# Will this change to a Trainium2 kernel pass its check?

The kernel runs 3 model parts in a row (swinl, fnetl, tinyllama) on the 8 cores of one Trainium2 chip. It is written with Tile and Bass and kept as a source tree under src/, which a build step joins into one file. The check builds it, runs it in the instruction-level simulator with the race detector on, and compares the outputs with a reference. The source before the change passes.

## The change

~~~diff
--- a/src/schedule.py
+++ b/src/schedule.py
@@ -29,6 +29,9 @@
         tinyllama(k)
         k.close(done, stores.arrivals(k))
     stores.run(k, outs)
+def marker(k, name, *after):
+    i = k.n_mark = getattr(k, "n_mark", -1) + 1
+    k.exchange.send("mk_" + name, k.t["mk_got"][:, :, 2 * i : 2 * i + 2].rearrange("p r c -> p r c"), k.t["mk"][:, :], *after, repeat="R p c -> S p R c")
 def hot(k, name="w_up1"):
     return k.t[name][:].rearrange("p k c -> p (k c)")[:, :512]
 def start(k):
@@ -43,6 +46,9 @@
         tiny_loads.stream_down(k),
     ):
         k.stream.add(loads)
+    nc.gpsimd.remote_dma_hostgen_rebase()
+    k.at["mk"] = k.pool.mark(nc.gpsimd.memset(k.t["mk"][:], 0.0))
+    marker(k, "start", k.at["mk"])
     nc.scalar.preload_act_table(ACT.Exp)
     swinl_loads.small(k)
     k.stream.until("w_k1")
@@ -59,11 +65,12 @@
     warm(k, 8, 7, t["ident"], 128)
     consts.reversal(k)
     k.at["v_ones"] = k.pool.mark(nc.gpsimd.memset(t["v"][:, :, :, 32:33], 1.0))
-    nc.gpsimd.remote_dma_hostgen_rebase()
     ln_in.transposed(k)
     consts.windows(k)
     consts.small(k, fnetl_config.EPS)
     k.rank_pool = nc.gpsimd.partition_id()
+    marker(k, "w_k1", k.at["w_k1"])
+    marker(k, "w_v1", k.at["w_v1"])
 def second_loads(k):
     k.sp.wait(k.at["s2"])
     k.stream.until("w_dn1")
@@ -74,8 +81,14 @@
     attention.run(k, lambda: second_loads(k))
     k.exchange.send("x_got", k.t["x_got"][:], k.t["x_own"][:], k.at["x_own"], rearrange="R (S b) f -> S (R b) f")
     nc.scalar.preload_act_table(ACT.Gelu_apprx_tanh)
+    marker(k, "w_o", k.at["w_o"])
+    marker(k, "w_dn1", k.at["w_dn1"])
     fnetl_loads.channels(k, "sin_d", k.pool_side, k.rank_pool)
     k.stream.pieces(4, k.at["mix_got2_sent"], k.at["x_got_sent"])
+    marker(k, "cos_d", k.at["cos_d"])
+    marker(k, "sin_d", k.at["sin_d"])
+    marker(k, "sin_t", k.at["sin_t"])
+    marker(k, "w_up2", k.at["w_up2"])
     consts.one_hot(k, 7)
     tables.spread(k, 2)
     consts.mean8(k, 3)
@@ -102,6 +115,7 @@
     warm(k, 8, 7, hot(k))
     mlp.up(k, "c", (4, 5, 6))
     mlp.down_channels(k, (0, 1, 7))
+    marker(k, "w_dn2", k.at["w_dn2"])
     fourier.begin(k)
     mlp.up(k, "d", (4, 5, 6))
     tables.transpose(k, (0, 1, 7))
@@ -158,6 +172,7 @@
     inputs.scale(k, 6)
     for i in range(3):
         mlp.reduce(k, i, k.at["z"])
+    marker(k, "w_up3_3", k.at["w_up33"])
 def tinyllama(k):
     gate_up.matmuls(k, range(4))
     inputs.rows(k, 2)
@@ -166,6 +181,7 @@
     gate_up.matmuls(k, range(4, 8))
     fnetl_mlp.down(k, 1, 0, 6, (k.act, k.act))
     fnetl_mlp.send(k, 1)
+    marker(k, "w_dn3", k.at["w_dn3_3"])
     mlp.finish_d(k, k.at["y0c0"], k.at["y0c1"])
     mlp.send_rows(k, k.at["y0c1"], k.at["y0d"])
     mlp.up(k, "e", (2, 3, 6))
--- a/src/tinyllama/plan.py
+++ b/src/tinyllama/plan.py
@@ -9,6 +9,8 @@
     ("rms_own", "w_dft", 32320, [128, 2], F32),
     ("rms", "w_dft", 32352, [128, 2], F32),
     ("square", "w_dft", 32384, [128, 128], BF16),
+    ("mk_got", "x2", 16384, [1, 8, 32], BF16),
+    ("mk", "const", 7520, [1, 2], BF16),
     ("zT", "w_dft", 17408, [128, 8, 128], BF16),
     ("hT3", "w_dft", 0, [128, 16, 128], BF16),
     ("th", "w_dft", 4096, [128, 704], F32),
~~~

## Review

The diff adds marker sends through k.exchange.send and moves remote_dma_hostgen_rebase in src/schedule.py. What order of loads, sends and phases surrounds the first hunks in that file?

~~~text
$ cat -n src/schedule.py | sed -n '1,80p'
1	from src import stores
2	from src.common import consts
3	from src.common.kernel import Kernel
4	from src.common.types import ACT
5	from src.common.warm import warm
6	from src.fnetl import config as fnetl_config
7	from src.fnetl import fourier
8	from src.fnetl import loads as fnetl_loads
9	from src.fnetl import mlp as fnetl_mlp
10	from src.fnetl import plan as fnetl_plan
11	from src.fnetl import tables, tokens
12	from src.swinl import attention, ln_in, ln_mid
13	from src.swinl import loads as swinl_loads
14	from src.swinl import mix, mlp, oproj
15	from src.swinl import plan as swinl_plan
16	from src.tinyllama import down, gate_up, inputs
17	from src.tinyllama import loads as tiny_loads
18	from src.tinyllama import plan as tiny_plan
19	def run(tc, ins, outs):
20	    k = Kernel(tc, ins)
21	    k.put_dram(swinl_plan.DRAM)
22	    for plan in (consts.PLAN, swinl_plan.PLAN, fnetl_plan.PLAN, tiny_plan.PLAN):
23	        k.put(plan)
24	    done = {}
25	    with tc.tile_critical(name="stack", done=done):
26	        start(k)
27	        swinl(k)
28	        fnetl(k)
29	        tinyllama(k)
30	        k.close(done, stores.arrivals(k))
31	    stores.run(k, outs)
32	def hot(k, name="w_up1"):
33	    return k.t[name][:].rearrange("p k c -> p (k c)")[:, :512]
34	def start(k):
35	    nc, t = k.nc, k.t
36	    for loads in (
37	        swinl_loads.stream(k),
38	        swinl_loads.stream_out(k),
39	        swinl_loads.stream_mlp(k),
40	        fnetl_loads.stream_tables(k),
41	        fnetl_loads.stream(k),
42	        tiny_loads.stream_gate_up(k),
43	        tiny_loads.stream_down(k),
44	    ):
45	        k.stream.add(loads)
46	    nc.scalar.preload_act_table(ACT.Exp)
47	    swinl_loads.small(k)
48	    k.stream.until("w_k1")
49	    swinl_loads.tables(k, k.sp_side, 1, 2)
50	    swinl_loads.small_late(k)
51	    fnetl_loads.small(k)
52	    tiny_loads.small(k)
53	    k.stream.until("w_v1")
54	    consts.first(k)
55	    k.pe.wait(k.at["ident"])
56	    warm(k, 46, 7, t["ident"], 128)
57	    ln_in.normalize(k)
58	    ln_in.columns(k)
59	    warm(k, 8, 7, t["ident"], 128)
60	    consts.reversal(k)
61	    k.at["v_ones"] = k.pool.mark(nc.gpsimd.memset(t["v"][:, :, :, 32:33], 1.0))
62	    nc.gpsimd.remote_dma_hostgen_rebase()
63	    ln_in.transposed(k)
64	    consts.windows(k)
65	    consts.small(k, fnetl_config.EPS)
66	    k.rank_pool = nc.gpsimd.partition_id()
67	def second_loads(k):
68	    k.sp.wait(k.at["s2"])
69	    k.stream.until("w_dn1")
70	    swinl_loads.block(k, k.rank_pool, k.at["s2"])
71	    fnetl_loads.channels(k, "cos_d", k.pool_side, k.rank_pool)
72	def swinl(k):
73	    nc = k.nc
74	    attention.run(k, lambda: second_loads(k))
75	    k.exchange.send("x_got", k.t["x_got"][:], k.t["x_own"][:], k.at["x_own"], rearrange="R (S b) f -> S (R b) f")
76	    nc.scalar.preload_act_table(ACT.Gelu_apprx_tanh)
77	    fnetl_loads.channels(k, "sin_d", k.pool_side, k.rank_pool)
78	    k.stream.pieces(4, k.at["mix_got2_sent"], k.at["x_got_sent"])
79	    consts.one_hot(k, 7)
80	    tables.spread(k, 2)
~~~

The lines show start() as printed: the rebase at line 62 and loads before it; they also show the x_got send at line 75 through k.exchange. The marker calls use the same k.exchange.send, so what does src/common/exchange.py do with the queue and semaphores?

~~~text
$ cat -n src/common/exchange.py | sed -n '1,60p'
1	class Exchange:
2	    def __init__(self, k):
3	        self.k, self.n = k, 0
4	    def send(self, name, dst, src, *after, **form):
5	        k, tc = self.k, self.k.tc
6	        got, sent = tc.alloc_semaphore(f"got_{self.n}", fresh=True), tc.alloc_semaphore(f"sent_{self.n}")
7	        self.n += 1
8	        k.pool.wait(*after)
9	        i = k.nc.gpsimd.remote_dma_broadcast_einops(dst, src, remote_sem=got, local_sem=sent, **form)
10	        k.at[name] = got, i.ins.remote_sem_inc()
11	        k.at[name + "_sent"] = sent, k.nc.gpsimd.remote_dma_broadcast_local_sem_inc
12	        k.sent.append(k.at[name + "_sent"])
~~~

The diff passes k.at entries to marker and uses k.pool.mark. How does the Kernel class set up the engines, the exchange and the memory, and what does close wait for?

~~~text
$ cat -n src/common/kernel.py | sed -n '1,80p'
1	from src.common.arena import Arena
2	from src.common.exchange import Exchange
3	from src.common.lanes import Lane
4	from src.common.stream import Side, Stream
5	class Kernel:
6	    def __init__(self, tc, ins):
7	        self.tc, self.nc, self.ins = tc, tc.nc, ins
8	        nc = tc.nc
9	        self.pe, self.act, self.dve = Lane(tc, nc.tensor, "pe"), Lane(tc, nc.scalar, "act"), Lane(tc, nc.vector, "dve")
10	        self.pool, self.sp = Lane(tc, nc.gpsimd, "pool"), Lane(tc, nc.sync, "sp")
11	        self.arena = Arena(nc)
12	        self.t, self.dram, self.at, self.sent = {}, {}, {}, []
13	        self.bank_free = {b: () for b in range(8)}
14	        self.stream, self.exchange = Stream(self), Exchange(self)
15	        self.act_side, self.pool_side, self.sp_side = Side(self, self.act, "aside"), Side(self, self.pool, "pside"), Side(self, self.sp, "sside")
16	    def put(self, plan):
17	        for name, zone, offset, shape, dtype in plan:
18	            self.t[name] = self.arena.put(name, zone, offset, shape, dtype)
19	    def put_dram(self, plan):
20	        for name, shape, dtype in plan:
21	            self.dram[name] = self.nc.dram_tensor(name, list(shape), dtype)
22	    def take(self, *banks):
23	        for b in banks:
24	            self.pe.wait(*self.bank_free[b])
25	    def give(self, marks, *banks):
26	        for b in banks:
27	            self.bank_free[b] = tuple(marks)
28	    def close(self, done, early):
29	        for sem, n in self.sent:
30	            self.pool.wait((sem, n))
31	        self.pool.mark(self.nc.gpsimd.memset(self.t["tiny"][:, 2:3], 0.0))
32	        early = dict(early)
33	        for name in list(early):
34	            for other in self.arena.aliases(name) if name in self.t else ():
35	                early.setdefault(other, early[name])
36	        rest = [self.arena.psum[:]] + [t[:] for n, t in self.t.items() if n not in early]
37	        for lane in (self.pe, self.act, self.dve, self.pool):
38	            done[lane.sem, lane.n] = list(rest)
39	        for name, marks in early.items():
40	            for sem, n in marks:
41	                done.setdefault((sem, n), []).append(self.t[name][:] if name in self.t else self.dram[name][:, :])
~~~

Exchange lines 4-12 showed that each send takes two semaphores, waits on the Pool lane, and adds to k.sent, which close at kernel.py lines 29-30 waits out. Where are the sends, and any broadcast, rebase or local count used in src?

~~~text
$ grep -rnE 'exchange\.send|_sent|remote_dma|_got|sem_inc|alloc_semaphore' src
src/swinl/mix.py:13:    k.exchange.send(f"mix_got{m}", t["mix_got"][:, m], t["mix"][:, m], k.at[f"mix{m}"], rearrange="R (S b) i c -> S (R b) i c")
src/swinl/mix.py:17:    k.pe.wait(k.at[f"mix_got{m}"])
src/swinl/mix.py:20:        inst = nc.tensor.transpose(pt[:, i, :], t["mix_got"][:, m, i, :], t["ident"][:])
src/swinl/ln_mid.py:50:        k.exchange.send(f"h2{batch}g{i}", out, src[:, lo:hi, :].rearrange("p k c -> p (k c)"), ready, *after, repeat="R p c -> S p R c")
src/swinl/ln_mid.py:60:    k.exchange.send("x1o", t["x1o"][:], t["x1c"][80:128, :], k.at["x1c0"], k.at["x1c1"], rearrange="R (a b) (S c) -> S (R b) a c", sizes={"a": 3, "S": 8})
src/swinl/mlp.py:60:            k.exchange.send(f"redc{j // 2}", dst, src, done[-2:], rearrange="R (S b) f -> S (R b) f")
src/swinl/mlp.py:63:    k.exchange.send(f"redd{i}", k.t["reds"][16 * g : 16 * g + 16, :], k.t["partd"][:, i, :], *after, reduce="R (S b) f -> S b f", op=OP.add)
src/swinl/mlp.py:66:    k.dve.wait(k.at["x1b"], *(k.at[f"redd{i}_sent"] for i in range(3)), *after)
src/swinl/mlp.py:71:    k.exchange.send(f"rede{i}", dst, src, k.at[f"parte{i}"], rearrange="R (S b) f -> S (R b) f")
src/swinl/mlp.py:102:    k.exchange.send("y0e", k.t["y0ge"][:], k.t["y0"][:32, :], *after, repeat="R (g b) c -> S (R b) g c", sizes={"g": 2})
src/swinl/plan.py:31:    ("mix_got", "w_l3", 17984, [128, 3, 2, 128], BF16),
src/swinl/plan.py:34:    ("x_got", "w_l3", 21056, [128, 768], BF16),
src/swinl/oproj.py:23:    k.pe.wait(k.at["x_got"])
src/swinl/oproj.py:25:        nc.tensor.matmul(k.arena.bank(n)[:, :384], lhsT=t["ident"][:], rhs=t["x_got"][:, 384 * n : 384 * n + 384], start=False, stop=False)
src/schedule.py:62:    nc.gpsimd.remote_dma_hostgen_rebase()
src/schedule.py:75:    k.exchange.send("x_got", k.t["x_got"][:], k.t["x_own"][:], k.at["x_own"], rearrange="R (S b) f -> S (R b) f")
src/schedule.py:78:    k.stream.pieces(4, k.at["mix_got2_sent"], k.at["x_got_sent"])
src/schedule.py:100:    k.stream.pieces(2, k.at["h2cg"], k.at["x1_1"], *(k.at[f"mix_got{m}_sent"] for m in range(3)))
src/schedule.py:153:    k.stream.until("w_dn3_3", k.at["z_sent"])
src/common/stream.py:7:        self.ring = [k.tc.alloc_semaphore(f"load_{i}") for i in range(RING + HEAD)]
src/common/stream.py:42:        sem = self.k.tc.alloc_semaphore(f"{self.name}_{self.n}")
src/common/lanes.py:3:        self.e, self.sem, self.n, self.seen = engine, tc.alloc_semaphore(f"{name}_lane"), 0, {}
src/common/exchange.py:6:        got, sent = tc.alloc_semaphore(f"got_{self.n}", fresh=True), tc.alloc_semaphore(f"sent_{self.n}")
src/common/exchange.py:9:        i = k.nc.gpsimd.remote_dma_broadcast_einops(dst, src, remote_sem=got, local_sem=sent, **form)
src/common/exchange.py:10:        k.at[name] = got, i.ins.remote_sem_inc()
src/common/exchange.py:11:        k.at[name + "_sent"] = sent, k.nc.gpsimd.remote_dma_broadcast_local_sem_inc
src/common/exchange.py:12:        k.sent.append(k.at[name + "_sent"])
src/common/gather.py:8:    got, sent = k.tc.alloc_semaphore(f"{name}_got", fresh=True), k.tc.alloc_semaphore(f"{name}_sent")
src/common/gather.py:20:                g.remote_dma(dst, src, remote_sem=got, local_sem=sent, pid=pid, routing_id=rid, dma_engine_mask=mask)
src/common/gather.py:21:            g.sem_inc(got, total)
src/common/gather.py:23:            g.sem_inc(sent, n * (16 - engines))
src/tinyllama/down.py:31:        k.exchange.send(f"red3_{n}", t["red3"][:, c], t["part3"][32:, c], done, rearrange="R (S b) f -> S (R b) f")
src/tinyllama/down.py:47:    k.exchange.send("y2g", t["y2g"][32:], t["y2"][:], done, repeat="R (n b) f -> S (R b) n f", sizes={"n": 4})
src/tinyllama/inputs.py:52:    k.exchange.send("rms", t["rms"][:], own[:16, :], m, repeat="R b f -> S (R b) f")
src/fnetl/tokens.py:85:    k.exchange.send(name, t["xT"][:, a], t["xTo"][:, a, :], done, repeat="R p f -> S p R f")
src/fnetl/tokens.py:88:    k.exchange.send(f"y1g{a}", dst, k.t["y1o"][:, a, :], k.at[f"y1o{a}"], *after, repeat="R (h b) c -> S (R b) h c", sizes={"h": 8})
src/fnetl/mlp.py:33:        lane.wait(last[n], k.at[f"yf{a}_sent"])
src/fnetl/mlp.py:39:    k.exchange.send(f"red2_{a}", t["red2"][:, a, :], t["part2"][:, a, :], k.at[f"part2_{a}"], *after, rearrange="R (S b) f -> S (R b) f")
src/fnetl/fourier.py:35:    k.exchange.send("xrow", k.t["xrow"][:], k.t["xs"][:], k.at["xs"], rearrange="R (S b) a c -> S b a R c")
src/fnetl/fourier.py:59:        lane.wait(k.at[f"yf_mm{a}_{n}"], k.at["x1o_sent"])
(41 lines in all)
~~~

The diff places mk_got in zone x2 at 16384 and mk in zone const at 7520. Which lines of src define zones x2 and const and lay tensors in them?

~~~text
$ grep -rnE '"x2"|"const"|x2:' src
src/swinl/plan.py:11:    ("colb", "const", 1152, [128, 48], BF16),
src/swinl/plan.py:12:    ("rows", "const", 1248, [6, 128], BF16),
src/swinl/plan.py:13:    ("cols", "const", 1504, [128, 60], F32),
src/swinl/plan.py:14:    ("b_o", "const", 1760, [1, 768], BF16),
src/swinl/plan.py:15:    ("b_dn1", "const", 3296, [1, 768], BF16),
src/swinl/plan.py:16:    ("st1", "const", 4832, [128, 2, 12], F32),
src/swinl/plan.py:17:    ("mv1", "const", 4928, [128, 2, 4], F32),
src/swinl/plan.py:18:    ("mx", "const", 4960, [128, 6, 4], F32),
src/swinl/plan.py:19:    ("rs", "const", 5056, [128, 3, 8], F32),
src/swinl/plan.py:20:    ("st2", "const", 5152, [128, 12], F32),
src/swinl/plan.py:21:    ("mv2", "const", 5216, [128, 4], F32),
src/swinl/plan.py:36:    ("x1", "x2", 0, [128, 768], F32),
src/swinl/plan.py:37:    ("xn2", "x2", 3072, [128, 768], BF16),
src/swinl/plan.py:38:    ("y0", "x2", 4608, [128, 768], BF16),
src/swinl/plan.py:39:    ("h2c", "x2", 6144, [128, 6, 48], BF16),
src/swinl/plan.py:40:    ("h2d", "x2", 6720, [128, 6, 48], BF16),
src/swinl/plan.py:41:    ("h2e", "x2", 7296, [128, 6, 32], BF16),
src/swinl/plan.py:52:    ("hide", "x2", 21856, [128, 3, 2, 128], BF16),
src/common/arena.py:3:    "const": 7680,
src/common/arena.py:11:    "x2": 27488,
src/common/consts.py:3:    ("ident", "const", 0, [128, 128], BF16),
src/common/consts.py:4:    ("wsel", "const", 256, [128, 256], BF16),
src/common/consts.py:5:    ("wsel12", "const", 5344, [96, 84], BF16),
src/common/consts.py:6:    ("eighth", "x2", 16128, [128, 128], BF16),
src/common/consts.py:7:    ("flip", "const", 768, [128, 32], BF16),
src/common/consts.py:8:    ("ones", "const", 832, [1, 128], BF16),
src/common/consts.py:9:    ("neg_half", "const", 1088, [128, 2], F32),
src/common/consts.py:10:    ("tiny", "const", 1120, [128, 8], F32),
src/common/consts.py:11:    ("ones_f", "const", 6112, [1, 128], F32),
src/common/consts.py:12:    ("eps_row", "const", 6624, [1, 4], F32),
src/common/consts.py:13:    ("mean8", "const", 6656, [128, 128], F32),
src/common/consts.py:14:    ("dev8", "const", 5600, [128, 128], F32),
src/common/consts.py:15:    ("mod16", "x2", 16896, [16, 128], BF16),
src/common/consts.py:16:    ("mod12", "x2", 17152, [12, 96], BF16),
src/common/consts.py:17:    ("blk8", "x2", 17408, [8, 128], BF16),
src/tinyllama/plan.py:6:    ("g_rows", "const", 7168, [16, 128], BF16),
src/tinyllama/plan.py:7:    ("g_col", "const", 7424, [128, 16], F32),
src/tinyllama/plan.py:8:    ("ms", "const", 7488, [128, 8], F32),
src/tinyllama/plan.py:17:    ("part3", "x2", 23392, [128, 2048], BF16),
src/tinyllama/plan.py:20:    ("red3", "x2", 17760, [96, 2048], BF16),
(45 lines in all)
~~~

The lists show eighth ending at x2 16384, mod16 starting at 16896 and ms ending at const 7520, but five lines were cut off. Which other tensors does the fnetl plan place in x2 or const?

~~~text
$ grep -rnE '^ +\("[a-zA-Z0-9_]+", "(x2|const)"|range\(|f"' src/fnetl/plan.py
6:    ("rows2", "x2", 14848, [8, 5, 128], BF16),
9:    ("gains", "x2", 13824, [128, 4, 128], BF16),
10:    ("b_up2b", "const", 5280, [128, 4], BF16),
11:    ("b_up2", "const", 5312, [128, 4], F32),
15:    ("xrow", "x2", 7680, [16, 3, 8, 128], BF16),
23:    ("x1f", "w_in", 19200, [128, 3, 128], F32),
~~~

The zone sizes const 7680 and x2 27488 stand in src/common/arena.py. How does that file place the zones?

~~~text
$ cat -n src/common/arena.py | sed -n '1,70p'
1	from src.common.types import F32
2	ZONES = {
3	    "const": 7680,
4	    "w_in": 24576,
5	    "w_o": 9216,
6	    "w_mlp1": 9216,
7	    "w_dft": 32768,
8	    "w_mlp2": 16384,
9	    "w_l3": 69632,
10	    "out": 13312,
11	    "x2": 27488,
12	}
13	class Arena:
14	    def __init__(self, nc):
15	        self.nc, at, self.base = nc, 0, {}
16	        total = sum(ZONES.values())
17	        self.slab = nc.alloc_sbuf_tensor("arena_slab", [128, total // 4], F32)
18	        start = nc.sbuf_base - total
19	        for zone, size in ZONES.items():
20	            self.base[zone] = start + at
21	            at += size
22	        self.psum = nc.alloc_psum_tensor("arena_psum", [128, 8 * 512], F32)
23	        self.span = {}
24	    def put(self, name, zone, offset, shape, dtype):
25	        size = 4 if dtype == F32 else 2
26	        for n in shape[1:]:
27	            size *= n
28	        assert offset % 32 == 0 and offset + size <= ZONES[zone], (name, offset, size)
29	        t = self.nc.alloc_sbuf_tensor_at(name, list(shape), dtype, offset=self.base[zone] + offset)
30	        self.span[name] = self.base[zone] + offset, self.base[zone] + offset + size
31	        return t
32	    def aliases(self, name):
33	        lo, hi = self.span[name]
34	        return [n for n, (a, b) in self.span.items() if n != name and a < hi and lo < b]
35	    def bank(self, b, n=1, dtype=F32):
36	        ap = self.psum[:, b * 512 : (b + n) * 512]
37	        return ap if dtype == F32 else ap.bitcast(dtype)
~~~

The grep shows that mlp.py line 63 is a send with reduce and that marker sends shift the numbering. How do lines 55 to 105 of src/swinl/mlp.py depend on the local semaphore?

~~~text
$ cat -n src/swinl/mlp.py | sed -n '46,105p'
46	    k.pe.wait(k.at["w_dn1"], *(k.at[f"hidc{m}"] for m in range(HIDDEN_TILES)))
47	    done = []
48	    for j in range(6):
49	        b = banks[j % len(banks)]
50	        k.take(b)
51	        out = k.arena.bank(b)[:, :384]
52	        for m in range(HIDDEN_TILES):
53	            inst = nc.tensor.matmul(out, lhsT=t["w_dn1"][:, m, 128 * j : 128 * j + 128], rhs=t["hidc"][:, m].rearrange("p a r -> p (a r)"), start=m == 0, stop=m == 2)
54	        lane = (k.dve, k.act)[j % 2]
55	        lane.wait(k.pe.mark(inst))
56	        done.append(copy(k, lane, t["partc"][:, j, :], out))
57	        k.give(done[-1:], b)
58	        if j % 2:
59	            dst, src = (t[name][:, j - 1 : j + 1, :].rearrange("p k r -> p (k r)") for name in ("redc", "partc"))
60	            k.exchange.send(f"redc{j // 2}", dst, src, done[-2:], rearrange="R (S b) f -> S (R b) f")
61	def reduce(k, i, *after):
62	    g = BATCHES["d"][0] + i
63	    k.exchange.send(f"redd{i}", k.t["reds"][16 * g : 16 * g + 16, :], k.t["partd"][:, i, :], *after, reduce="R (S b) f -> S b f", op=OP.add)
64	    k.sent.append(k.at[f"redd{i}"])
65	def finish_d(k, *after):
66	    k.dve.wait(k.at["x1b"], *(k.at[f"redd{i}_sent"] for i in range(3)), *after)
67	    for rows in (slice(32, 64), slice(64, 80)):
68	        k.at["y0d"] = k.dve.mark(k.nc.vector.tensor_tensor(out=k.t["y0"][rows, :], in0=k.t["reds"][rows, :], in1=k.t["x1"][rows, :], op=OP.add))
69	def send(k, i):
70	    dst, src = (k.t[name][:, i, :] for name in ("rede", "parte"))
71	    k.exchange.send(f"rede{i}", dst, src, k.at[f"parte{i}"], rearrange="R (S b) f -> S (R b) f")
72	def finish_e(k, b0):
73	    nc, t = k.nc, k.t
74	    k.take(b0, b0 + 1)
75	    for n in range(2):
76	        c, out = slice(384 * n, 384 * n + 384), k.arena.bank(b0 + n)[:, :384]
77	        for g in range(2):
78	            k.pe.wait(k.at[f"rede{g}"])
79	            at = 128 - 16 * g
80	            inst = nc.tensor.matmul(out, lhsT=t["wsel"][:, at : at + 128], rhs=t["rede"][:, g, c], start=g == 0, stop=g == 1)
81	        k.dve.wait(k.pe.mark(inst), k.at["x1b"])
82	        k.at["y0e_rows"] = k.dve.mark(nc.vector.tensor_tensor(out=t["y0"][:32, c], in0=out[:32, :], in1=t["x1"][:32, c], op=OP.add))
83	        k.give([k.at["y0e_rows"]], b0 + n)
84	def critical_rows(k, b0):
85	    nc, t = k.nc, k.t
86	    k.take(b0, b0 + 1)
87	    k.pe.wait(k.at["xrow"], k.at["consts"])
88	    for n in range(2):
89	        out = k.arena.bank(b0 + n)[:, :384]
90	        for a in range(3):
91	            at = 128 - 16 * (5 + a)
92	            x = t["xrow"][:, a].rearrange("b r (j c) -> b j r c", c=16)[:, 3 * n : 3 * n + 3]
93	            inst = nc.tensor.matmul(out, lhsT=t["wsel"][:16, at : at + 128], rhs=x, start=a == 0, stop=a == 2)
94	        k.act.wait(k.pe.mark(inst))
95	        k.at[f"y0c{n}"] = copy(k, k.act, t["y0"][64:128, 384 * n : 384 * n + 384], out[64:128, :])
96	        k.give([k.at[f"y0c{n}"]], b0 + n)
97	def send_rows(k, *after):
98	    rows = k.dram["y0g"][:, :768].rearrange("(g r b) c -> r g b c", r=8, b=16)
99	    own = [(rows[0][g - 2], k.t["y0"][16 * g : 16 * g + 16, :]) for g in range(2, 8)]
100	    to_rank0(k, "y0g", lambda r: [(rows[r], k.t["y0"][32:128, :])], own, *after)
101	def send_last_rows(k, *after):
102	    k.exchange.send("y0e", k.t["y0ge"][:], k.t["y0"][:32, :], *after, repeat="R (g b) c -> S (R b) g c", sizes={"g": 2})
~~~

mk_got ends at 16896, where mod16 begins, rows2 ends at 16128, and arena line 28 is met by const 7520. Line 64 adds the redd arrival to k.sent, while marker leaves its got semaphore unwaited. Where does lib/concourse define alloc_semaphore and its fresh ids?

~~~text
$ grep -rnE 'fresh|def (alloc_semaphore|free_semaphore|remote_sem_inc|release_sem)|remote_dma_hostgen_rebase|unawaited|never waited' lib/concourse
(library or docs, not printed)
~~~

The grep pointed to lib/concourse/tile_rust.pyi lines 734 to 751 for alloc_semaphore and its fresh ids. Do lines 640 to 719 of that file reach alloc_semaphore and say what happens to an id that a remote core increments and nothing waits on?

~~~text
$ cat -n lib/concourse/tile_rust.pyi | sed -n '640,719p'
(library or docs, not printed)
~~~

The other hazard is the queue: the Pool lane waits in marker before a later load of channels. What stands between lines 79 and 158 of src/schedule.py, and when is w_dn3_3 streamed before its marker?

~~~text
$ cat -n src/schedule.py | sed -n '79,158p'
79	    consts.one_hot(k, 7)
80	    tables.spread(k, 2)
81	    consts.mean8(k, 3)
82	    inputs.gain(k, 7)
83	    oproj.begin(k)
84	    warm(k, 10, 6, hot(k, "w_v"))
85	    mix.transpose(k, 0, 4)
86	    ln_in.more_columns(k)
87	    mix.transpose(k, 1, 5)
88	    oproj.add(k, 0)
89	    mix.transpose(k, 2, 3)
90	    oproj.add(k, 1)
91	    oproj.residual(k)
92	    oproj.add(k, 2)
93	    warm(k, 4, 7, hot(k, "w_v"))
94	    ln_mid.normalize(k)
95	    ln_mid.transposed(k)
96	    ln_mid.send(k, "c")
97	    ln_mid.to_channels(k)
98	    warm(k, 14, 7, hot(k, "w_v"))
99	    ln_mid.send(k, "d", k.at["h2cg"])
100	    k.stream.pieces(2, k.at["h2cg"], k.at["x1_1"], *(k.at[f"mix_got{m}_sent"] for m in range(3)))
101	    k.pe.wait(k.at["w_up1"])
102	    warm(k, 8, 7, hot(k))
103	    mlp.up(k, "c", (4, 5, 6))
104	    mlp.down_channels(k, (0, 1, 7))
105	    fourier.begin(k)
106	    mlp.up(k, "d", (4, 5, 6))
107	    tables.transpose(k, (0, 1, 7))
108	    warm(k, 2, 0, hot(k))
109	def fnetl(k):
110	    t, both = k.t, (k.dve, k.act)
111	    k.stream.pieces(1, k.at["redc2"])
112	    for i in range(3):
113	        fourier.add(k, i)
114	    warm(k, 2, 0, hot(k))
115	    fourier.send_rows(k)
116	    fourier.positions(k, 2, 1, 7, k.act)
117	    warm(k, 2, 0, hot(k))
118	    fourier.channels(k, 2, 0, both)
119	    fourier.send(k, 2)
120	    fourier.positions(k, 0, 2, 2, k.dve)
121	    tokens.begin_first(k, 2, 6)
122	    for a in range(2):
123	        fourier.channels(k, a, (4, 0)[a], both)
124	        fourier.send(k, a)
125	    tokens.add(k, "yf2", 2, 6)
126	    tokens.first(k, (2,), (6,), (lambda: tokens.begin_first(k, 0, 2), lambda: tokens.begin_first(k, 1, 3)))
127	    k.stream.pieces(3, k.at["yf2"])
128	    tokens.send_transposed(k, "xT2", t["x1hi"][:, 2, :], 2, k.at["x1hi2"], 7, k.dve)
129	    ln_mid.send(k, "e")
130	    tokens.low_part(k, 2)
131	    for a in range(2):
132	        warm(k, 2, 7, hot(k))
133	        tokens.add(k, f"yf{a}", a, 2 + a)
134	    warm(k, 5, 7, hot(k))
135	    k.stream.pieces(5, k.at["xT2"])
136	    tokens.first(k, (0, 1), (2, 3), (lambda: fnetl_mlp.up(k, 2, 3, (4, 5, 0, 1)), tokens.nothing))
137	    fnetl_mlp.down(k, 2, 2, 4, both)
138	    fnetl_mlp.send(k, 2)
139	    for a in range(2):
140	        tokens.send_transposed(k, f"xT{a}", t["x1hi"][:, a, :], a, k.at[f"x1hi{a}"], (7, 6)[a], k.dve)
141	    for a in range(2):
142	        tokens.low_part(k, a)
143	    k.stream.pieces(2, k.at["red2_2"])
144	    tokens.begin_second(k, 2, 6)
145	    for i in range(3):
146	        mlp.down(k, "d", i, (0, 4)[i % 2], (k.act, k.act))
147	    mlp.critical_rows(k, 2)
148	    warm(k, 2, 7, hot(k))
149	    tokens.add(k, "red2_2", 2, 6)
150	    tokens.second(k, (2,), (6,), (lambda: warm(k, 3, 7, hot(k)), lambda: warm(k, 4, 7, hot(k))))
151	    k.pool.wait(*(k.at[f"partd{i}"] for i in range(3)))
152	    tokens.send_transposed(k, "z", t["y1o"][:, 2, :], 2, k.at["y1o2"], 7, k.dve)
153	    k.stream.until("w_dn3_3", k.at["z_sent"])
154	    inputs.squares(k)
155	    fnetl_mlp.up(k, 0, 2, (2, 3))
156	    inputs.transposed(k)
157	    inputs.sort(k)
158	    inputs.scale(k, 6)
~~~

Line 153 streams w_dn3_3 after z_sent, before the diff's last marker; lines 640-719 of tile_rust.pyi stopped short of alloc_semaphore, so that question stays open. What do the docs say of a remote_sem that nothing waits on?

~~~text
$ grep -rnE 'remote_sem|fresh=|arriv.*(end|exit|finish)|(end|exit|finish).*arriv|hostgen_rebase|remote.*(end of the kernel|kernel ends|clear)' docs
(library or docs, not printed)
~~~

The docs lines did not show what becomes of a remote_sem that nothing waits on, and the alloc_semaphore text at tile_rust.pyi lines 734-751 was seen only as grep fragments. The load marks and Pool queue order stay partly unread. Does the check report the unwaited arrivals, and as which kind of failure?

## Verdict

1. The diff adds marker sends on the Pool lane, a two-element source mk, a landing tensor mk_got, and an earlier rebase.
2. Memory: eighth ends at x2 16128 + 256 = 16384; mk_got covers 16384 to 16384 + 8*32*2 = 16896, where mod16 starts. ms ends at const 7488 + 32 = 7520, where mk starts. The five lines cut from the first list are the five x2 and const entries of src/fnetl/plan.py, printed by the next grep, so the two lists together leave both places free.
3. Source: marker start waits for the memset mark through exchange.py line 8. Each marker has its own columns 2*i, and R picks the sender's row, so landings are separate.
4. Local side: exchange.py line 12 adds the sent count to k.sent, and kernel.py lines 29-30 wait for it in close.
5. Remote side: exchange.py line 6 gives each marker a got semaphore. marker adds no wait for it. mlp.py line 64 adds the redd arrival to k.sent, whereas finish_d at line 66 waits for redd sent counts; close therefore covers that arrival. Nothing in the diff does this for markers. A late increment is then unordered with a clear of that semaphore on this core. This weighs most, and likely comes out as a semaphore race.
6. Open: stream.py ring counts, the Pool waiting on loads ahead of later sends, and semaphore supply were not read; each is weighed as less likely.

Forecast: semaphore race.

## The check

~~~text
tile_stack_swinl_fnetl_tinyllama.py: 37 modules, 1601 lines
E   concourse.bass_interp.WorkerRaceCondition: Worker process crashed during simulation: 1 (exit code 1), 2 (exit code 1), 3 (exit code 1), 4 (exit code 1), 5 (exit code 1), 6 (exit code 1), 7 (exit code 1), 8 (exit code 1)
E   Worker 1 raised bass_rust.SemaphoreRace: Pool (I-4124) clears semaphore 120:got_0 from 16 to 0 but is not ordered after these increments of it, which may then land after it:
E     core 0 (I-214) (incremented it to 2)
E     core 5 (I-214) (incremented it to 4)
E     core 4 (I-214) (incremented it to 6)
E     core 1 (I-214) (incremented it to 8)
E     core 2 (I-214) (incremented it to 10)
E     core 7 (I-214) (incremented it to 12)
E     core 3 (I-214) (incremented it to 14)
E     core 6 (I-214) (incremented it to 16)
E   (The other workers' errors are in this exception's `raised`, and on stderr.)
1 failed
~~~

## Finding the cause

The check answered with a SemaphoreRace on got_0, the arrival semaphore of the first send, marker start. That agrees with the hazard left by marker's missing arrival wait. Does awaiting each marker's arrival in close, as mlp.py line 64 does for redd, order the clear?

The message names semaphore 120, got_0: Pool (I-4124) clears it from 16 to 0 without order after the eight increments by I-214, one from each of cores 0 to 7. exchange.py line 6 allocates got_n, and n is 0 for the first send, which is now the new marker start in start(). exchange.py lines 10-12 record the arrival in k.at but add only the sent count to k.sent. kernel.py lines 29-30 wait for the entries of k.sent, so the arrival of a marker is never awaited there, and marker itself awaits nothing of it. The clear can therefore precede another core's increment. The send line in marker, with no arrival kept for close, set it off; the diff's other markers go through the same line. mlp.py line 64 shows the needed entry for redd.

~~~diff
--- a/src/schedule.py
+++ b/src/schedule.py
@@ -32,6 +32,7 @@
 def marker(k, name, *after):
     i = k.n_mark = getattr(k, "n_mark", -1) + 1
     k.exchange.send("mk_" + name, k.t["mk_got"][:, :, 2 * i : 2 * i + 2].rearrange("p r c -> p r c"), k.t["mk"][:, :], *after, repeat="R p c -> S p R c")
+    k.sent.append(k.at["mk_" + name])
 def hot(k, name="w_up1"):
     return k.t[name][:].rearrange("p k c -> p (k c)")[:, :512]
 def start(k):
~~~

The clear of got_0 and of the other marker arrivals should be ordered after all their increments, because Pool waits for each full count in close. The kernel likely passes; the remaining risk is a second fault in the load marks or queue order, which the first race may have hidden.

~~~text
tile_stack_swinl_fnetl_tinyllama.py: 37 modules, 1602 lines
Relative error of output 0 in the simulator: 4.323e-03
Relative error of output 1 in the simulator: 5.455e-03
Relative error of output 2 in the simulator: 6.836e-03
1 passed
~~~

## Why

Each marker goes through k.exchange.send. In src/common/exchange.py, line 10 records the arrival in k.at, but line 12 adds only the sent entry to k.sent, whose entries Pool waits for in close (src/common/kernel.py, lines 29-30). The change as first made waits for no marker's arrival. The check raised SemaphoreRace: Pool (I-4124) clears got_0, the first marker's arrival semaphore, without order after the increments by I-214 on cores 0 to 7. With one line appending each marker's arrival to k.sent, the check passed. That run treated all markers at once and the message names only got_0, so the others are not isolated. In these runs, marker arrivals that nothing waited for failed at the clear of got_0, and the same arrivals awaited by Pool in close passed.

Read before the verdict: src/schedule.py:1-80, src/common/exchange.py:1-60, src/common/kernel.py:1-80, src/common/arena.py:1-70, src/swinl/mlp.py:46-105, lib/concourse/tile_rust.pyi:640-719, src/schedule.py:79-158.
